# Will this change to a Trainium2 kernel pass its check?

The kernel runs 3 model parts in a row (swinl, fnetl, tinyllama) on the 8 cores of one Trainium2 chip. It is written with Tile and Bass and kept as a source tree under src/, which a build step joins into one file. The check builds it, runs it in the instruction-level simulator with the race detector on, and compares the outputs with a reference. The source before the change passes.

## The change

~~~diff
--- a/src/schedule.py
+++ b/src/schedule.py
@@ -16,7 +16,7 @@
 from src.tinyllama.run import llama
 STAGES = ["s_load", "s_qkv", "s_attn", "s_proj", "s_up", "s_down", "s_out",
           "f_mix", "f_norm", "f_up", "f_down", "f_end", "t_norm", "t_up", "t_down", "t_end"]
-EXCHANGES = ["att", "h2", "part0", "part1", "y", "x", "pq", "hc", "hr", "fc", "fr", "tn", "tx", "fy", "tp", "ty"]
+EXCHANGES = ["att", "h2", "part0", "part1", "y", "x", "pq", "hc", "hr", "fc", "fr", "tn", "tx", "fy", "tp", "ty", "pa", "pb", "pc"]
 def make_plan(vec):
     plan = Plan(STAGES)
     plan_consts(plan, STAGES[0], STAGES[-1])
--- a/src/swinl/plan.py
+++ b/src/swinl/plan.py
@@ -41,5 +41,7 @@
     for n in range(2):
         plan.add(f"s_part_in{n}", [P, c.HALF], BF, first, "s_down")
     plan.add("s_y_all", [P, 8, c.D], BF, first, "t_end")
-    return ["s_att_in", "s_h2_in", "s_part_in0", "s_part_in1", "s_y_all"]
+    for x in "abc":
+        plan.add(f"s_probe_{x}", [P, 32], BF, first, "t_end")
+    return ["s_probe_a", "s_probe_b", "s_probe_c", "s_att_in", "s_h2_in", "s_part_in0", "s_part_in1", "s_y_all"]
 
--- a/src/swinl/run.py
+++ b/src/swinl/run.py
@@ -22,6 +22,9 @@
     s_qkv.norm_in(net, lambda: first.turn(net))
     build_rest(net)
     net.nc.gpsimd.memset(net.tile("t_got")[:], 0.0)
+def probe(net, x, src):
+    net.ex.send_pieces("p" + x, lambda r: [(net[f"s_probe_{x}"][:], src)], lambda r: r ^ 1)
+    net.ex.wait("p" + x, 16, net[f"s_probe_{x}"][:], block=True)
 def swin(net, stream):
     ex = net.ex
     _, early, late, last = net.vec.groups
@@ -30,6 +33,7 @@
     s_load.spread_bias(net, 0, (), range(1, 2))
     s_qkv.project_q(net, 1)
     s_load.spread_bias(net, 0, (), range(2, 4))
+    probe(net, "a", net["s_hT"][:, 5, 1, 0:32])
     s_qkv.project_k(net, 0)
     s_qkv.project_k(net, 1)
     s_load.spread_bias(net, 1, (2, 3), range(2, 3))
@@ -40,6 +44,7 @@
     net.banks.use(s_config.ATTEND_BANKS)
     attend.soften(net, 0, 0)
     s_qkv.project_q(net, 2)
+    probe(net, "b", net["s_qT"][:, 2, 1, 0:32])
     attend.soften(net, 0, 1)
     s_qkv.project_v(net, 1)
     attend.soften(net, 0, 2)
@@ -48,6 +53,8 @@
     for g, later in enumerate([(0, 3), (1, 0), (1, 1), (1, 2)]):
         attend.turn(net, 0, g, g == 1)
         attend.soften(net, *later)
+        if g == 0:
+            probe(net, "c", net["s_v"][:, 1, 0, 0:32])
     attend.mix(net, 0, lambda: attend.turn(net, 1, 0, True), lambda: attend.turn(net, 1, 1))
     attend.soften(net, 1, 3)
     sent = s_proj.peer_tokens(net)
~~~

## Review

The diff adds three exchanges, pa, pb and pc, and a helper that calls send_pieces and wait on net.ex with block=True. Where are send_pieces, wait, EXCHANGES and the exchange object defined, and which callers in src use them?

~~~text
$ grep -rnE 'send_pieces|EXCHANGES|ex\.wait|def wait|block=|Exchange|ex\.send' src
src/swinl/run.py:85:        net.ex.send_pieces("y", lambda r: [(every[part, r, :], rows[part, :])] if r else [], 0)
src/schedule.py:3:from src.common.exchange import Exchange
src/schedule.py:19:EXCHANGES = ["att", "h2", "part0", "part1", "y", "x", "pq", "hc", "hr", "fc", "fr", "tn", "tx", "fy", "tp", "ty"]
src/schedule.py:36:        net.ex = ex = Exchange(net, EXCHANGES, [net.tile(n) for n in received])
src/common/exchange.py:3:class Exchange:
src/common/exchange.py:21:    def wait(self, name, count, *buffers, block=False):
src/common/exchange.py:23:    def send_pieces(self, name, pieces_of, to):
src/common/exchange.py:40:        self.send_pieces(name, lambda r: [(dst, src)], lambda r: r ^ 1)
src/tinyllama/run.py:11:        net.ex.send_pieces("tp", lambda r: [(got[:t, r, :], part[:t, s, :])] if r != s else [], s)
src/tinyllama/run.py:18:    ex.wait("tp", ex.from_others, got[:])
src/tinyllama/run.py:21:    ex.send_pieces("ty", lambda r: [(rows[:t, r, :], rows[:t, 0, :])] if r else [], 0)
src/tinyllama/run.py:24:        ex.wait("y", ex.gains["y"], net["s_y_all"][:])
src/tinyllama/run.py:26:        ex.wait("fy", ex.gains["fy"], net["f_rows_r"][:])
src/tinyllama/run.py:28:        ex.wait("ty", ex.gains["ty"], rows[:])
src/fnetl/norm.py:50:    net.ex.send_pieces("fy", lambda r: [(rows[p : p + k, slot, :], rows[at : at + k, 0, :]) for at, k, p, slot in pieces("r", r)] if r else [], 0)
src/fnetl/run.py:12:    ex.wait("x", count, net["f_x"][:])
src/fnetl/run.py:20:    ex.wait("pq", count, net["f_pq_in"][:], block=True)
src/fnetl/run.py:31:        ex.wait("h" + n, count, every[:])
src/fnetl/run.py:37:    send_part(net, "c", block=True)
src/fnetl/run.py:46:    ex.wait("tn", count, net["t_xn"][:])
src/fnetl/run.py:50:    ex.wait("tx", count, net["f_rows_c"][:])
src/fnetl/run.py:54:    send_part(net, "r", block=True)
src/fnetl/run.py:56:def send_part(net, n, block=False):
src/fnetl/run.py:59:    ex.wait("f" + n, count, net[f"f_got_{n}"][:], block=block)
~~~

The list shows Exchange in src/common/exchange.py, with wait at line 21 and send_pieces at line 23, and schedule.py line 36 building it from EXCHANGES and the received tiles. How does send_pieces send, and what does block=True add to wait?

~~~text
$ cat -n src/common/exchange.py | sed -n '1,60p'
1	from concourse.replica_groups import get_cc_xor_peer_info
2	from src.common.base import CORES, ENG, GROUPS
3	class Exchange:
4	    def __init__(self, net, names, buffers):
5	        self.net, self.slot = net, {n: i for i, n in enumerate([*names, "sent"])}
6	        self.held = net.tc.collective(replica_groups=GROUPS, sems=len(self.slot), shared_outs=[b[:] for b in buffers])
7	        self.cc = self.held.__enter__()
8	        self.gains = {}
9	        self.sent = dict.fromkeys(range(CORES), 0)
10	        self.from_others = 3 * 16 + 4 * 8
11	    def close(self):
12	        self.held.__exit__(None, None, None)
13	    def sem(self, name):
14	        return self.cc.sems[self.slot[name]]
15	    def gather(self, name, every, mine):
16	        return self.cc.remote_dma_broadcast_einops(every, mine, remote_sem=self.sem(name), repeat="R p f -> S p R f")
17	    def gather_rows(self, name, every, mine):
18	        return self.cc.remote_dma_broadcast_einops(every, mine, remote_sem=self.sem(name), repeat="R p f -> S (R p) f")
19	    def turn(self, name, got, sent):
20	        return self.cc.remote_dma_broadcast_einops(got, sent, remote_sem=self.sem(name), rearrange="R P S F -> S P R F")
21	    def wait(self, name, count, *buffers, block=False):
22	        return self.cc.wait_inc(self.sem(name), count, acquire=list(buffers), block_collective=block)
23	    def send_pieces(self, name, pieces_of, to):
24	        gains = {}
25	        for arm in self.net.tc.SwitchCoreId([ENG.Pool], n=128):
26	            rank = arm.logical % CORES
27	            pieces = pieces_of(rank)
28	            if not pieces:
29	                continue
30	            target = to(rank) if callable(to) else to
31	            peer = get_cc_xor_peer_info(arm.logical, rank ^ target)
32	            for dst, src in pieces:
33	                self.cc.remote_dma(dst, src, remote_sem=self.sem(name), local_sem=self.sem("sent"), pid=peer.peer_pid,
34	                                   routing_id=peer.peer_routing_id, dma_engine_mask=peer.peer_dma_mask)
35	            gains[rank] = len(pieces) * peer.peer_dma_mask.bit_count()
36	        self.gains[name] = self.gains.get(name, 0) + sum(gains.values())
37	        for rank, n in gains.items():
38	            self.sent[rank] += n
39	    def swap(self, name, dst, src):
40	        self.send_pieces(name, lambda r: [(dst, src)], lambda r: r ^ 1)
41	        self.wait(name, 16, dst)
42	    def ended(self, *sources):
43	        (count,) = set(self.sent.values())
44	        self.cc.wait_inc(self.sem("sent"), count, acquire_for_writing=list(sources), block_collective=True)
45	        self.sent = dict.fromkeys(self.sent, 0)
46	    def settle(self):
47	        for arm in self.net.tc.SwitchCoreId([ENG.Pool], n=128):
48	            self.cc.wait_inc(self.sem("sent"), self.sent[arm.logical % CORES], block_collective=True)
~~~

Lines 25-38 of exchange.py send per rank on Pool, add to the sem sent and count into self.sent; lines 21-22 pass block as block_collective, whose meaning these lines did not show. From the hunks in src/swinl/run.py: what surrounds the three probes, and where are ended or settle called for their sources?

~~~text
$ cat -n src/swinl/run.py | sed -n '1,80p'
1	from src.common.banks import ALL_BANKS
2	from src.common.base import ACT, ENG
3	from src.common.consts import build_first, build_rest, build_zeros
4	from src.common.filler import warm
5	from src.common.tables import preload
6	from src.fnetl import load as f_load
7	from src.swinl import attend, config as s_config, load as s_load, mlp as s_mlp, proj as s_proj, qkv as s_qkv
8	from src.tinyllama import load as t_load
9	def start(net, stream):
10	    first, early, late, _ = net.vec.groups
11	    qkv = s_load.load_qkv(net)
12	    build_zeros(net)
13	    net.read_core([ENG.PE, ENG.DVE, ENG.Pool])
14	    stream.issue("first", s_load.load_x(net) + qkv[:1] + early.loads(net) + qkv[1:])
15	    preload(net, ACT.Exp)
16	    stream.issue("bias", first.loads(net) + s_load.load_bias(net, 0) + s_load.load_bias(net, 1), queue=net.nc.scalar)
17	    build_first(net)
18	    s_load.clear_rows(net)
19	    stream.issue("attention", s_load.load_wo(net) + s_load.load_rows(net) + late.loads(net))
20	    stream.issue("mlp", s_load.load_mlp(net))
21	    warm(net, 11)
22	    s_qkv.norm_in(net, lambda: first.turn(net))
23	    build_rest(net)
24	    net.nc.gpsimd.memset(net.tile("t_got")[:], 0.0)
25	def swin(net, stream):
26	    ex = net.ex
27	    _, early, late, last = net.vec.groups
28	    s_qkv.turn_in(net)
29	    s_qkv.project_q(net, 0, lambda: early.turn(net))
30	    s_load.spread_bias(net, 0, (), range(1, 2))
31	    s_qkv.project_q(net, 1)
32	    s_load.spread_bias(net, 0, (), range(2, 4))
33	    s_qkv.project_k(net, 0)
34	    s_qkv.project_k(net, 1)
35	    s_load.spread_bias(net, 1, (2, 3), range(2, 3))
36	    s_qkv.project_k(net, 2)
37	    s_load.spread_bias(net, 1, (2, 3), range(3, 4))
38	    s_qkv.project_v(net, 0)
39	    s_load.spread_bias(net, 1, (2, 3), range(1, 2))
40	    net.banks.use(s_config.ATTEND_BANKS)
41	    attend.soften(net, 0, 0)
42	    s_qkv.project_q(net, 2)
43	    attend.soften(net, 0, 1)
44	    s_qkv.project_v(net, 1)
45	    attend.soften(net, 0, 2)
46	    mixes = f_load.load_mix(net)
47	    stream.issue("cos", f_load.load_rows(net) + last.loads(net))
48	    for g, later in enumerate([(0, 3), (1, 0), (1, 1), (1, 2)]):
49	        attend.turn(net, 0, g, g == 1)
50	        attend.soften(net, *later)
51	    attend.mix(net, 0, lambda: attend.turn(net, 1, 0, True), lambda: attend.turn(net, 1, 1))
52	    attend.soften(net, 1, 3)
53	    sent = s_proj.peer_tokens(net)
54	    ex.swap("att", net["s_att_in"][:], net["s_att"][:])
55	    stream.issue("sin", mixes + f_load.load_mlp(net), gate=sent)
56	    preload(net, ACT.Gelu_apprx_tanh)
57	    for g in (2, 3):
58	        attend.turn(net, 1, g)
59	    attend.mix(net, 1, lambda: s_proj.open_x1(net), lambda: [s_proj.add_peer(net, "s_att_in", n, False) for n in range(2)])
60	    net.banks.use([b for b in ALL_BANKS if b not in s_config.X1_BANKS])
61	    stream.issue("gate_0", t_load.load_gate(net)[:2])
62	    late.turn(net)
63	    s_proj.own_tokens(net)
64	    warm(net, 12)
65	    s_proj.norm_mid(net)
66	    warm(net, 2)
67	    ex.swap("h2", net["s_h2_in"][:], net["s_h2T"][:])
68	    s_mlp.up(net, 1)
69	    s_mlp.own(net, 0)
70	    last.turn(net)
71	    net.nc.gpsimd.memset(net.tile("f_pq")[:], 0.0)
72	    s_mlp.up(net, 0)
73	    for n in range(2):
74	        s_mlp.partial(net, n)
75	        ex.swap(f"part{n}", net[f"s_part_in{n}"][:], net[f"s_part{n}"][:])
76	    s_mlp.own(net, 1, slice(0, 8))
77	    s_mlp.finish(net, 0)
78	    s_mlp.own(net, 1, slice(8, None))
79	    s_mlp.finish(net, 1)
80	    net.banks.use(ALL_BANKS)
~~~

The diff places the probes behind lines 32, 42 and 50 of src/swinl/run.py, which call spread_bias, project_q and attend.soften, and no ended or settle stands in lines 1 to 80. From wait_inc, block_collective and shared_outs in exchange.py: where does the library define what they order and what they refuse?

~~~text
$ grep -rnE 'block_collective|shared_outs|def wait_inc|def remote_dma|acquire_for_writing|def collective' lib/concourse
(library or docs, not printed)
~~~

The search pointed to lib/concourse/tile.py lines 607 to 679, which describe the collective's token and waits, and to open_sends.py line 656. Reading tile.py there: does a blocking wait stand in the order of the sends, is a sender's source protected, and is there a limit on slots or sends?

~~~text
$ cat -n lib/concourse/tile.py | sed -n '596,672p'
(library or docs, not printed)
~~~

Tile.py lines 636-644 showed that Tile does not follow when a send with local_sem has read its source, and leaves it to the kernel to announce this by a wait that names the source; by lines 605-611 the collective's transfers and waits keep their program order on Pool, and a wait with block_collective=True executes there. Hazards: source overwritten while unsent, Pool blocked in a cycle, sent counts, SBUF placement, unwritten source slices. From attend.turn and soften near the probes: which engines run them and what do they read?

~~~text
$ cat -n src/swinl/attend.py | sed -n '1,70p'
1	from src.common.base import ACT, ALU, AX, P, ds
2	from src.common.colnorm import widen
3	from src.common.turns import transpose_blocks
4	from src.swinl import config as c
5	GROUPS = [[(0, 0), (1, 0), (0, 1), (1, 1)], [(0, 2), (1, 2), (0, 3), (1, 3)], [(2, 0), (2, 1)], [(2, 2), (2, 3)]]
6	PLACE = {4 * chunk + i: (g, s) for g, heads in enumerate(GROUPS) for s, (chunk, i) in enumerate(heads)}
7	def slots(g):
8	    return [(s, 4 * chunk + i, chunk, i) if len(GROUPS[g]) == 4 else (2 * s, 4 * chunk + i, chunk, i)
9	            for s, (chunk, i) in enumerate(GROUPS[g])]
10	def scores(net, t, g, out):
11	    nc, half = net.nc, net.own if t == 0 else net.peer
12	    for s, head, _, _ in slots(g):
13	        i = head // len(c.BIAS_HEADS[0])
14	        bias = net[f"s_bias{i}"][:, head - c.BIAS_HEADS[i][0], ds(half * P, 2 * P)]
15	        nc.tensor.matmul(out[:, s, :], net["flip"][:], bias, start=s % 2 == 0, stop=False, skip_group_check=True)
16	    for s, _, chunk, i in sorted(slots(g), key=lambda x: (x[2], x[3])):
17	        rows = slice(32 * i, 32 * i + 32)
18	        nc.tensor.matmul(out[:, s, :], net["s_qT"][rows, chunk, t], net["s_kT"][rows, chunk], start=False, stop=True, skip_group_check=True)
19	def soften(net, t, g):
20	    nc, nmax, p = net.nc, net.tile(f"s_nmax{t}"), net.tile(f"s_p{g}")
21	    two = net.banks.two(4, 2 * P)
22	    scores(net, t, g, two)
23	    each, (chunk, i) = len(GROUPS[g]) // 2, GROUPS[g][0]
24	    out = nmax[:].rearrange("p (ch i) -> p i ch", i=4)[:, i : i + 2, chunk : chunk + each]
25	    nc.vector.tensor_reduce(out, two[:].rearrange("p (b s) r -> p b s r", b=2)[:, :, :each], AX.X, ALU.max, negate=True)
26	    for j, (s, head, _, _) in enumerate(slots(g)):
27	        nc.scalar.activation(p[:, j].rearrange("p a b -> p (a b)"), two[:, s, :], ACT.Exp, bias=nmax[:, head : head + 1])
28	def turn(net, t, g, on_act=False):
29	    nc, p, pT, n = net.nc, net[f"s_p{g}"], net.tile(f"s_pT{g}"), 2 * len(GROUPS[g])
30	    bank = net.banks.bf16(n, P)
31	    transpose_blocks(nc, bank, [p[:, i // 2, i % 2, :] for i in range(n)], net["ident"])
32	    return (nc.scalar.copy if on_act else nc.vector.tensor_copy)(pT[:].rearrange("p h r t -> p (h r) t"), bank[:])
33	def mix(net, t, first, second):
34	    nc, inv, m, out = net.nc, net.tile(f"s_sum{t}"), net.tile(f"s_mix{t}"), net.tile(f"s_mixT{t}")
35	    bank = net.banks.f32(c.HEADS, c.HD + 1)
36	    for head in range(c.HEADS):
37	        g, s = PLACE[head]
38	        for r in range(2):
39	            nc.tensor.matmul(bank[:, head, :], net[f"s_pT{g}"][:, s, r], net["s_v"][:, r, head, :], start=r == 0, stop=r == 1)
40	    nc.vector.reciprocal(inv[:], bank[:, :, c.HD])
41	    nc.vector.tensor_tensor(m[:].rearrange("p (h e) -> p h e", e=c.HD), bank[:, :, 0 : c.HD],
42	                            inv[:].unsqueeze(2).broadcast_to([P, c.HEADS, c.HD]), ALU.mult)
43	    first()
44	    bank = net.banks.bf16(c.KC, P)
45	    transpose_blocks(nc, bank, [m[:, j * P : (j + 1) * P] for j in range(c.KC)], net["ident"])
46	    nc.vector.tensor_tensor(out[:], bank[:], widen(net.vec.cols(net, "swinl_b_v"), P), ALU.add)
47	    second()
~~~

Lines 10-32 of attend.py show no Pool instruction: scores and transposes use tensor, the others vector and scalar. They show readers of s_qT, and mix reads s_v at line 39. From the first listing's wait on x in src/fnetl/run.py line 12: who closes the sent count, for which sources, and how does Pool continue after swin?

~~~text
$ cat -n src/fnetl/run.py | sed -n '1,62p'
1	from itertools import chain
2	from src.common.base import ACT
3	from src.common.filler import Filler, Warm, drive, warm
4	from src.common.tables import preload
5	from src.common.views import flat
6	from src.fnetl import config as f_config, load as f_load, mix as f_mix, mlp as f_mlp, norm as f_norm
7	from src.swinl.run import send_rows
8	from src.tinyllama import config as t_config, load as t_load, mlp as t_mlp
9	def fnet(net, stream):
10	    ex, y = net.ex, net["s_y"]
11	    count = ex.turn("x", net["f_x"][:], y[:])
12	    ex.wait("x", count, net["f_x"][:])
13	    ex.ended(*(net[n][:] for n in ("s_att", "s_h2T", "s_part0", "s_part1")))
14	    for i in range(2):
15	        f_load.build_first(net, i)
16	    net.read_core()
17	    warm(net, 10)
18	    f_mix.mix_tokens(net)
19	    count = ex.turn("pq", net["f_pq_in"][:], net["f_pq"][:])
20	    ex.wait("pq", count, net["f_pq_in"][:], block=True)
21	    send_rows(net, (0, 1))
22	    warm(net, 12)
23	    z = f_mix.mix_features(net)
24	    t_mlp.clear(net, t_config.BLOCKS)
25	    gate, up = t_load.load_gate(net), t_load.load_up(net)
26	    stream.issue("gate_1", gate[2:] + up[:1], gate=net.first["features"])
27	    drive(f_norm.norm_a(net, z), Warm(net))
28	    for n in "cr":
29	        every, h = net[f"f_h_all_{n}"], net[f"f_h_{n}"]
30	        count = ex.gather("h" + n, flat(every), h[:].rearrange("p k t -> p (k t)"))
31	        ex.wait("h" + n, count, every[:])
32	    f_norm.residual(net)
33	    warm(net, 12)
34	    f_mlp.up(net, "c")
35	    Filler(f_mlp.down_steps(net, "c")).rest()
36	    stream.issue("up_0", up[1:2], gate=net.first["down_c"])
37	    send_part(net, "c", block=True)
38	    send_rows(net, (2,))
39	    rest = Filler(chain(f_mlp.up_steps(net, "r"), f_mlp.down_steps(net, "r")))
40	    rest.run(29)
41	    norm = f_norm.norm_b(net, "c")
42	    rest.run(next(norm))
43	    stream.issue("up_1", up[2:], gate=net.first["norm_c"])
44	    drive(chain(norm, t_mlp.norm(net)), rest)
45	    count = ex.gather("tn", flat(net["t_xn"]), net["t_send"][:].rearrange("p k t -> p (k t)"))
46	    ex.wait("tn", count, net["t_xn"][:])
47	    mine = net.tile("f_mine_c")[: f_config.CRIT, :]
48	    f_norm.turn_out(net, "c", mine)
49	    count = ex.gather_rows("tx", net["f_rows_c"][: 8 * f_config.CRIT, :], mine)
50	    ex.wait("tx", count, net["f_rows_c"][:])
51	    rest.rest()
52	    warm(net, 6)
53	    preload(net, ACT.Silu)
54	    send_part(net, "r", block=True)
55	    send_rows(net, (3,))
56	def send_part(net, n, block=False):
57	    ex = net.ex
58	    count = ex.turn("f" + n, flat(net[f"f_got_{n}"]), flat(net[f"f_part_{n}"]))
59	    ex.wait("f" + n, count, net[f"f_got_{n}"][:], block=block)
60	def hand_over(net, stream):
61	    yield 0
62	    yield 0
~~~

Line 13 of src/fnetl/run.py closes the sent count for s_att, s_h2T, s_part0 and s_part1, and names none of s_hT, s_qT and s_v. The x exchange (lines 11-12) stands before it, and the pq exchange (lines 19-20) after it. The probe sources depend on memory reuse: between which stages does the plan hold every tile, and how does Plan place them?

~~~text
$ grep -rnE 'plan\.add\(|class Plan|STAGES|plan\.(place|pin|reuse|share|alias|at)|def add\(' src/swinl
src/swinl/plan.py:39:    plan.add("s_att_in", [P, c.D], BF, first, "s_proj")
src/swinl/plan.py:40:    plan.add("s_h2_in", [P, c.KD, P], BF, first, "s_up")
src/swinl/plan.py:42:        plan.add(f"s_part_in{n}", [P, c.HALF], BF, first, "s_down")
src/swinl/plan.py:43:    plan.add("s_y_all", [P, 8, c.D], BF, first, "t_end")
~~~

The search gave src/swinl/plan.py lines 39, 40, 42 and 43 only, so the stages of s_hT, s_qT and s_v were not shown there. Reading the head of that file: from which stage to which stage is each of the three sources planned, and what other tiles start when they end?

~~~text
$ cat -n src/swinl/plan.py | sed -n '1,45p'
1	from src.common.base import BF, F32, P
2	from src.swinl import config as c
3	def plan_swinl(plan):
4	    add = plan.add
5	    add("s_x", [P, 2, c.D], BF, "s_load", "s_proj")
6	    for w in (c.WQ, c.WK, c.WV):
7	        w.plan(plan, "s_load", "s_qkv")
8	    c.WO.plan(plan, "s_load", "s_proj")
9	    c.WU.plan(plan, "s_load", "s_up")
10	    c.WD.plan(plan, "s_load", "s_down")
11	    for i, heads in enumerate(c.BIAS_HEADS):
12	        add(f"s_bias{i}", [P, len(heads), c.BIAS], BF, "s_load", "s_attn")
13	    add("s_bo", [P, c.D], BF, "s_load", "s_proj")
14	    add("s_bd", [P, c.D], BF, "s_load", "s_down")
15	    add("s_stats", [P, 4, 6], F32, "s_load", "s_up")
16	    add("s_mv", [P, 4], F32, "s_load", "s_up")
17	    add("s_hn", [P, 2, c.D], BF, "s_load", "s_qkv")
18	    add("s_hT", [P, c.KD, 2, P], BF, "s_load", "s_qkv")
19	    add("s_qT", [P, c.KC, 2, P], BF, "s_qkv", "s_attn")
20	    add("s_kT", [P, c.KC, 2, P], BF, "s_qkv", "s_attn")
21	    add("s_v", [P, 2, c.HEADS, c.HD + 1], BF, "s_qkv", "s_attn")
22	    for g, heads in enumerate((4, 4, 2, 2)):
23	        add(f"s_p{g}", [P, heads, 2, P], BF, "s_qkv", "s_attn")
24	        add(f"s_pT{g}", [P, heads, 2, P], BF, "s_qkv", "s_attn")
25	    for t in range(2):
26	        add(f"s_nmax{t}", [P, c.HEADS], F32, "s_qkv", "s_attn")
27	        add(f"s_sum{t}", [P, c.HEADS], F32, "s_attn", "s_attn")
28	        add(f"s_mix{t}", [P, c.C], BF, "s_attn", "s_attn")
29	        add(f"s_mixT{t}", [P, c.KC, P], BF, "s_attn", "s_proj")
30	    add("s_att", [P, c.D], BF, "s_attn", "s_out")
31	    add("s_h2", [P, c.D], BF, "s_proj", "s_up")
32	    add("s_h2T", [P, c.KD, P], BF, "s_proj", "s_out")
33	    for t in range(2):
34	        add(f"s_hid{t}", [P, c.KH, P], BF, "s_up", "s_down")
35	    for n in range(2):
36	        add(f"s_part{n}", [P, c.HALF], BF, "s_down", "s_out")
37	    add("s_y", [P, 8, P], BF, "s_down", "t_end")
38	def receive_swinl(plan, first):
39	    plan.add("s_att_in", [P, c.D], BF, first, "s_proj")
40	    plan.add("s_h2_in", [P, c.KD, P], BF, first, "s_up")
41	    for n in range(2):
42	        plan.add(f"s_part_in{n}", [P, c.HALF], BF, first, "s_down")
43	    plan.add("s_y_all", [P, 8, c.D], BF, first, "t_end")
44	    return ["s_att_in", "s_h2_in", "s_part_in0", "s_part_in1", "s_y_all"]
~~~

Lines 18 to 21 of src/swinl/plan.py show s_hT planned to s_qkv and s_qT and s_v planned to s_attn, while s_sum, s_mix and s_att start at s_attn. Whether they land on the sources' bytes depends on the Plan named in schedule.py: how does it place, and which tiles start at s_attn or s_proj?

~~~text
$ grep -rnE 'class Plan|"s_attn", "[^"]*"|"s_proj", "[^"]*"|"s_up", "[^"]*"|def (place|pack|lay|solve|offsets|open|tile)\b|offset' src
src/swinl/plan.py:27:        add(f"s_sum{t}", [P, c.HEADS], F32, "s_attn", "s_attn")
src/swinl/plan.py:28:        add(f"s_mix{t}", [P, c.C], BF, "s_attn", "s_attn")
src/swinl/plan.py:29:        add(f"s_mixT{t}", [P, c.KC, P], BF, "s_attn", "s_proj")
src/swinl/plan.py:30:    add("s_att", [P, c.D], BF, "s_attn", "s_out")
src/swinl/plan.py:31:    add("s_h2", [P, c.D], BF, "s_proj", "s_up")
src/swinl/plan.py:32:    add("s_h2T", [P, c.KD, P], BF, "s_proj", "s_out")
src/swinl/plan.py:34:        add(f"s_hid{t}", [P, c.KH, P], BF, "s_up", "s_down")
src/schedule.py:17:STAGES = ["s_load", "s_qkv", "s_attn", "s_proj", "s_up", "s_down", "s_out",
src/common/arena.py:4:class Plan:
src/common/arena.py:13:    def place(self):
src/common/arena.py:34:    def tile(self, name):
src/common/arena.py:36:        return self.pool.tile(list(e["shape"]), e["dtype"], name=name, tag=name, offset=e["at"])
src/common/banks.py:18:        return self.pool.tile([P, *shape], dtype, name=name, tag=name, offset=bank * BANK_BYTES)
src/common/net.py:16:    def tile(self, name):
src/tinyllama/plan.py:5:    c.WG.plan(plan, "s_proj", "t_up")
src/tinyllama/plan.py:13:    add("t_hid", [P, len(c.NT), c.T], BF, "s_up", "t_down")
src/build.py:89:            self.edits.append((n.lineno, n.col_offset, n.end_col_offset, new))
src/build.py:95:                self.edit(n.lineno, n.col_offset, n.id, new)
src/build.py:103:                        self.edits.append((a.lineno, a.col_offset, a.end_col_offset, f"{a.name} as {self.prefix}{short}"))
src/build.py:105:                        self.edits.append((a.lineno, a.col_offset, a.end_col_offset, f"{a.name}, {short} as {self.prefix}{short}"))
src/build.py:108:            self.edits.append((n.lineno, n.col_offset, n.end_col_offset, "global " + ", ".join(self.prefix + x for x in n.names)))
src/build.py:112:            self.edit(n.lineno, line.index(n.name.encode(), line.index(b"class " if isinstance(n, ast.ClassDef) else b"def ", n.col_offset) + 4), n.name, self.prefix + n.name)
src/build.py:181:    def place(name):
src/fnetl/plan.py:6:        add(f"f_{name}", [P, c.IN_TILES, c.S], BF, "s_attn", "f_mix")
src/fnetl/plan.py:8:    c.CD.plan(plan, "s_attn", "f_mix")
src/fnetl/plan.py:9:    c.SD.plan(plan, "s_attn", "f_mix")
src/fnetl/plan.py:10:    c.WU.plan(plan, "s_attn", "t_up")
src/fnetl/plan.py:11:    c.WD.plan(plan, "s_attn", "t_up")
~~~

The search placed Plan in src/common/arena.py and showed the entries of src/fnetl/plan.py lines 6 and 8 to 11 starting at s_attn, while src/tinyllama/plan.py line 5 starts its gate weight at s_proj. Reading the arena: which stage intervals count as overlapping, in what order are bytes chosen, and what is the capacity?

~~~text
$ cat -n src/common/arena.py | sed -n '1,50p'
1	from src.common.base import elems, size_of
2	SBUF_BYTES = 207 * 1024
3	ALIGN = 64
4	class Plan:
5	    def __init__(self, stages):
6	        self.order = {s: i for i, s in enumerate(stages)}
7	        self.entries = {}
8	    def add(self, name, shape, dtype, born, dies, at=None):
9	        assert name not in self.entries, name
10	        need = -(-elems(shape) * size_of(dtype) // ALIGN) * ALIGN
11	        self.entries[name] = dict(name=name, shape=shape, dtype=dtype, need=need,
12	                                  born=self.order[born], dies=self.order[dies], at=at)
13	    def place(self):
14	        placed = []
15	        todo = sorted(self.entries.values(), key=lambda e: (e["at"] is None, -(e["dies"] - e["born"]) * e["need"], e["name"]))
16	        for e in todo:
17	            busy = sorted((f["at"], f["at"] + f["need"]) for f in placed if f["born"] <= e["dies"] and e["born"] <= f["dies"])
18	            if e["at"] is None:
19	                at = 0
20	                for lo, hi in busy:
21	                    if at + e["need"] <= lo:
22	                        break
23	                    at = max(at, hi)
24	                e["at"] = at
25	            assert e["at"] + e["need"] <= SBUF_BYTES, f"{e['name']} does not fit: {e['at']} + {e['need']}"
26	            placed.append(e)
27	        return max(e["at"] + e["need"] for e in placed)
28	class Arena:
29	    def __init__(self, tc, plan):
30	        self.plan = plan
31	        self.top = plan.place()
32	        self.held = tc.tile_pool(name="arena", bufs=1)
33	        self.pool = self.held.__enter__()
34	    def tile(self, name):
35	        e = self.plan.entries[name]
36	        return self.pool.tile(list(e["shape"]), e["dtype"], name=name, tag=name, offset=e["at"])
37	    def close(self):
38	        self.held.__exit__(None, None, None)
~~~

Lines 13 to 27 of src/common/arena.py place each entry at the first gap among placed entries with overlapping stages, and line 2 sets the capacity to 207 * 1024 bytes; the SBUF top, the offsets and a semaphore limit were not printed and stay open. The read lines leave a risk open: the reuse of the bytes of s_hT, s_qT or s_v before the probe sends have read them. Does the changed kernel pass?

## Verdict

1. The change adds slots pa, pb and pc, three received tiles of 64 bytes per partition, and three sends to rank r ^ 1, each with a wait that Pool executes.
2. Deadlock: every core sends before it waits, in the same program order, and attend.py 10-47 names no Pool instruction. No cycle was seen; spread_bias and the rest of Pool's queue were not read.
3. Counts: each probe has its own slot and waits for 16, as swap does (exchange.py 39-41). The sent slot is waited for by value in ended (42-45), which counts the probes through self.sent.
4. Sources: ended in fnetl/run.py 13 names none of s_hT, s_qT and s_v, which die at s_qkv and s_attn (plan.py 18-21), and arena.py 17 lets tiles born later take their bytes. This weighs most. The arrival of pb shows that the peer passed its pa wait, so the read of s_hT is done; pc does the same for s_qT and att for s_v. A load or an engine write to the bytes of s_hT, or the gate_0 load (run.py 61) to those of s_v before att is acquired, stays open, since offsets were not read.
5. SBUF headroom (arena.py 25) and the limit on collective semaphores are open too. The outcome judged likely is a pass.

Forecast: passes.

## The check

~~~text
tile_stack_swinl_fnetl_tinyllama.py: 40 modules, 1290 lines
Relative error of output 0 in the simulator: 4.279e-03
Relative error of output 1 in the simulator: 5.211e-03
Relative error of output 2 in the simulator: 6.702e-03
1 passed
~~~

## What the pass rests on

The changed kernel passed, so the sources open in the trace did not fire, though the pass shows no cause. The probes raise the one shared slot sent, which lines 37-45 of src/common/exchange.py count and wait for. Where in src are ended, settle, self.sent and that slot used?

~~~text
$ grep -rnE 'ended\(|settle\(|\.sent\b|"sent"' src
src/common/exchange.py:5:        self.net, self.slot = net, {n: i for i, n in enumerate([*names, "sent"])}
src/common/exchange.py:9:        self.sent = dict.fromkeys(range(CORES), 0)
src/common/exchange.py:33:                self.cc.remote_dma(dst, src, remote_sem=self.sem(name), local_sem=self.sem("sent"), pid=peer.peer_pid,
src/common/exchange.py:38:            self.sent[rank] += n
src/common/exchange.py:42:    def ended(self, *sources):
src/common/exchange.py:43:        (count,) = set(self.sent.values())
src/common/exchange.py:44:        self.cc.wait_inc(self.sem("sent"), count, acquire_for_writing=list(sources), block_collective=True)
src/common/exchange.py:45:        self.sent = dict.fromkeys(self.sent, 0)
src/common/exchange.py:46:    def settle(self):
src/common/exchange.py:48:            self.cc.wait_inc(self.sem("sent"), self.sent[arm.logical % CORES], block_collective=True)
src/tinyllama/run.py:22:    ex.settle()
src/fnetl/run.py:13:    ex.ended(*(net[n][:] for n in ("s_att", "s_h2T", "s_part0", "s_part1")))
~~~

Until that list is seen, the open point is how the race detector treats a wait that fewer increments than those outstanding can satisfy. Where does the race detector's stub in the library describe SemaphoreRace and the increments that a wait may meet?

~~~text
$ grep -rnE 'SemaphoreRace|[Ss]emaphore race|RaceCondition' lib/concourse
(library or docs, not printed)
~~~

The list shows the slot sent counted at exchange.py line 38 and waited for in ended, called at src/fnetl/run.py line 13, and in settle, called at src/tinyllama/run.py line 22; the stub named SemaphoreRace without its conditions. The patch leaves pa, pb and pc out of that count. Does the kernel then fail, and with which message?

The count on the slot sent guards the reads of the sources: the probes and the swaps raise the same slot on each core, and ended waits for all of them together before it releases s_att, s_h2T, s_part0 and s_part1. With the probes left out of self.sent, the increments of three probes can take the place of those of three swaps, so the wait in ended can be met while the swaps still read. The detector should likely report that different increments can meet one wait.

~~~diff
--- a/src/common/exchange.py
+++ b/src/common/exchange.py
@@ -34,7 +34,7 @@
                                    routing_id=peer.peer_routing_id, dma_engine_mask=peer.peer_dma_mask)
             gains[rank] = len(pieces) * peer.peer_dma_mask.bit_count()
         self.gains[name] = self.gains.get(name, 0) + sum(gains.values())
-        for rank, n in gains.items():
+        for rank, n in (gains.items() if name not in ("pa", "pb", "pc") else ()):
             self.sent[rank] += n
     def swap(self, name, dst, src):
         self.send_pieces(name, lambda r: [(dst, src)], lambda r: r ^ 1)
~~~

The build likely succeeds and the run stops with SemaphoreRace on the sent slot at the wait in ended, line 44 of src/common/exchange.py, because surplus probe increments can satisfy it early.

~~~text
tile_stack_swinl_fnetl_tinyllama.py: 40 modules, 1290 lines
E   concourse.bass_interp.WorkerRaceCondition: Worker process crashed during simulation: 1 (exit code 1), 2 (exit code 1), 5 (exit code 1), 6 (exit code 1)
E   Worker 1 raised bass_rust.SemaphoreRace: Pool (I-7355) waits for semaphore $138 collective_19_88 >= 64, which can be met by Pool (I-319) (incremented it to 16), Pool (I-512) (incremented it to 32), Pool (I-722) (incremented it to 48), Pool (I-988) (incremented it to 64) and also by Pool (I-988) (incremented it to 64), Pool (I-1249) (incremented it to 80), Pool (I-1639) (incremented it to 96), Pool (I-1784) (incremented it to 112): on hardware the wait may pass after either.
E   (The other workers' errors are in this exception's `raised`, and on stderr.)
1 failed
~~~

## Why

The three probes raise the same slot, sent, as the four swaps. In src/common/exchange.py, send_pieces adds each send's increments to self.sent (line 38) and ended waits for that total (lines 43-44), so its count took in the probes. The broken run bears this out: with pa, pb and pc left out, Pool waited for 64 while increments reached 112, and worker 1 raised SemaphoreRace: the first four or the last four of seven increments could meet the wait. The runs do not isolate what keeps s_hT, s_qT and s_v safe: ended does not name them, and neither their offsets nor block=True was varied. In these runs the wait in ended held where its count included every send before it on sent, and failed where three were left out.

Read before the verdict: src/common/exchange.py:1-60, src/swinl/run.py:1-80, lib/concourse/tile.py:596-672, src/swinl/attend.py:1-70, src/fnetl/run.py:1-62, src/swinl/plan.py:1-45, src/common/arena.py:1-50.
